# Will this change to a Trainium2 kernel pass its check?

The kernel runs 3 model parts in a row (persimmon, moonl, qwen317) on the 8 cores of one Trainium2 chip. It is written with Tile and Bass and kept as a source tree under src/, which a build step joins into one file. The check builds it, runs it in the instruction-level simulator with the race detector on, and compares the outputs with a reference. The source before the change passes.

## The change

~~~diff
--- a/src/common/fold.py
+++ b/src/common/fold.py
@@ -11,8 +11,8 @@
         hold(pe, bank.free)
         if bias:
             pe.matmul(bank.f32[:rows, :], bias[0][:, :rows], bias[1][:, cut], start=True, stop=False)
-        for j, tile in enumerate(received):
-            first, ends = not bias and j == 0, j == len(received) - 1
+        for at, (j, tile) in enumerate(received):
+            first, ends = not bias and at == 0, at == len(received) - 1
             last = pe.matmul(bank.f32[:rows, :], adder(job, j, rows), tile[:, cut], start=first, stop=ends)
         full = job.P.tick(last)
         hold(dve, full)
--- a/src/moonl/middle.py
+++ b/src/moonl/middle.py
@@ -8,7 +8,7 @@
     received = [getattr(m, f"recv{t}") for t in HALVES[half]]
     job.touch(x, res)
     hold(job.dve, *job.tail_marks[half])
-    marks, read = fold(job, [r[:, :WIDTH] for r in received], n, WIDTH, banks, x[:n, :], res[:])
+    marks, read = fold(job, [(j, r[:, :WIDTH]) for j, r in enumerate(received)], n, WIDTH, banks, x[:n, :], res[:])
     job.result(received, [read])
     return norm(job, half, res[:], marks, m.middle_normed)
 
--- a/src/moonl/tail.py
+++ b/src/moonl/tail.py
@@ -1,13 +1,15 @@
 from src.common.fold import fold
 from src.common.order import hold
 from src.moonl.config import HALVES, WIDTH, rows
-def rows_out(job, half, banks):
+def rows_out(job, half, banks, only=None):
     m, n = job.mem, rows(half)
     out, res = getattr(m, f"yrows{half}"), getattr(m, f"res2{half}")
-    received = [getattr(m, f"recv{t}")[:, :WIDTH] for t in HALVES[half]]
+    tiles = [t for t in HALVES[half] if only in (None, t)]
+    received = [getattr(m, f"recv{t}") for t in tiles]
+    places = [(t - HALVES[half][0], r[:, :WIDTH]) for t, r in zip(tiles, received)]
     job.touch(res)
-    marks, read = fold(job, received, n, WIDTH, banks, res[:], out[:n, :])
-    job.result([out, *(getattr(m, f"recv{t}") for t in HALVES[half])], [*marks, read])
+    marks, read = fold(job, places, n, WIDTH, banks, res[:], out[:n, :])
+    job.result([out, *received], [*marks, read])
 def pages(job, tiles):
     m = job.mem
     return [(getattr(m, f"leaf{t}"), getattr(m, f"yrows{t // 3}")[16 * (t % 3) : 16 * (t % 3) + 16, :]) for t in tiles]
--- a/src/persimmon/middle.py
+++ b/src/persimmon/middle.py
@@ -15,7 +15,7 @@
     hold(job.pe, job.bias_row_marks[0], job.ones_ready)
     hold(dve, *own)
     bias = m.ones[0:1, :], m.bias_rows[0:1, :]
-    marks, read = fold(job, received, ROWS, WIDTH, banks, rows, res, bias)
+    marks, read = fold(job, list(enumerate(received)), ROWS, WIDTH, banks, rows, res, bias)
     hold(dve, *marks)
     parts = [res[:, 512 * i : 512 * i + 512] for i in range(4)]
     mean, scale, ready = layer_stats(job, parts, EPS, m.room2[:ROWS, :])
--- a/src/persimmon/plan.py
+++ b/src/persimmon/plan.py
@@ -49,7 +49,7 @@
         put(f"relu{i}", (128, 384), F32, 151552 + 1536 * i, (3, 4))
     attend.place(mem, "p_", 173056, (1, 2))
     for i in range(3):
-        put(f"send{i}", (128, 2048), BF16, 181248 + 4096 * i, (1, 11))
+        put(f"send{i}", (128, 2048), BF16, 181248 + 4096 * i, (1, 10))
     put("flipped0", (128, 16, 48), BF16, 193536, (0, 4))
     put("flipped1", (128, 16, 48), BF16, 195072, (0, 4))
     put("rows0", (48, 2048), BF16, 196608, (0, 11))
--- a/src/persimmon/tail.py
+++ b/src/persimmon/tail.py
@@ -9,7 +9,7 @@
     job.touch(res, m.ones, m.bias_rows)
     hold(job.pe, job.bias_row_marks[1], job.ones_ready)
     bias = m.ones[32:33, :], m.bias_rows[32:33, :]
-    marks, read = fold(job, received, ROWS, WIDTH, banks, res, rows, bias)
+    marks, read = fold(job, list(enumerate(received)), ROWS, WIDTH, banks, res, rows, bias)
     job.result([rows, *received], [*marks, read])
     return marks
 def pages(job):
--- a/src/qwen317/finish.py
+++ b/src/qwen317/finish.py
@@ -9,9 +9,13 @@
     weights = lambda g, cut: m.wo3[:, g, cut]
     copies, _ = partial_sums(job, banks, rows, GROUP, weights, WIDTH, out, (mixed, job.wo3_mark), SEQUENCES)
     job.result([m.y3], copies)
+    return copies
+def keep_own(job, received):
+    job.touch(job.mem.y3)
+    job.result([received], [job.V.tick(job.dve.tensor_copy(received[:SEQUENCES, :], job.mem.y3[:]))])
 def total(job, received, banks):
     m = job.mem
     job.touch(m.x3)
-    marks, read = fold(job, [received], SEQUENCES, WIDTH, banks, m.x3[:], m.y3[:])
-    job.result([m.y3, received], [*marks, read])
+    marks, read = fold(job, [(0, received)], SEQUENCES, WIDTH, banks, m.x3[:], m.y2[:])
+    job.result([m.y2, received], [*marks, read])
 
--- a/src/qwen317/plan.py
+++ b/src/qwen317/plan.py
@@ -21,6 +21,7 @@
     put("pick", (32, 2), F32, 209248, (8, 11))
     put("x3", (16, 2048), BF16, 173056, (11, 11))
     put("h3", (16, 2048), BF16, 122880, (11, 11))
+    put("y2", (16, 2048), BF16, 193536 - 4096, (11, 11))
     put("y3", (16, 2048), BF16, 126976, (11, 11))
     put("h3T", (128, 16, 32), BF16, 131072, (11, 11))
     put("qk3", (32, 2, 128), F32, 132096, (11, 11))
--- a/src/schedule.py
+++ b/src/schedule.py
@@ -1,5 +1,5 @@
 from src.common.attend import advance, finish
-from src.common.warm import keep
+from src.common.order import hold
 from src.moonl import attention as m_attention
 from src.moonl import config as m_config
 from src.moonl import enter as m_enter
@@ -201,28 +201,36 @@
                 copies, _ = m_mlp.down(job, t, rows, banks, gate_up.ready)
                 job.result([rows], copies)
             x.scatter(narrow(received[t]), narrow(rows))
-    down(4, 3, 0)
+    down(4, 3)
+    with job.section():
+        m_tail.rows_out(job, 1, m.ring(6, 7), only=4)
+    x.stack_rows(narrow(received[5]), m.yrows1[16:32, :])
+    down(0, 1)
+    with job.section():
+        normed = q_enter.pick(job, m.recv5, q_banks)
+    down(2)
     with job.section():
         m_tail.rows_out(job, 1, m.ring(6, 7))
-    x.stack_rows(narrow(received[5]), m.yrows1[16:32, :])
-    down(1, 2)
     x.to_first(m_tail.pages(job, (3, 4)))
     with job.section():
-        normed = q_enter.pick(job, m.recv5, q_banks)
-    with job.section():
+        q_enter.flip(job, normed, flip_bank)
+        q_project.project(job, m.banks[5])
         m_tail.rows_out(job, 0, m.ring(6, 7))
     x.to_first(m_tail.pages(job, range(3)))
     with job.section():
-        keep(job, m.banks[5], 4)
-        q_enter.flip(job, normed, flip_bank)
-        q_project.project(job, m.banks[5])
         scored = q_attend.scores(job, m.banks[6], flip_bank)
         softened = q_attend.soften(job, m.banks[6], scored)
         mixed = q_attend.values(job, m.banks[7], flip_bank, softened)
-        q_finish.product(job, mixed, q_banks, m.y3)
-    x.stack_rows(m.recv4[:], m.y3[:])
+        copies = q_finish.product(job, mixed, q_banks, m.y3)
+        hold(job.dve, *copies)
+        q_finish.keep_own(job, m.recv4)
+    x.to_first([(m.recv4, m.y3[:])])
+    with job.tc.If(job.rank < 1):
+        x.store(job.outs[1], m_tail.pages(job, range(5)), range(5))
     with job.section():
         q_finish.total(job, m.recv4, q_banks)
+    with job.tc.If(job.rank < 1):
+        job.sp.dma_start(job.outs[2][:, :], m.y2[:])
 def run(job):
     p_plan.place(job.mem)
     m_plan.place(job.mem)
@@ -236,7 +244,4 @@
             persimmon_attention_up(job, own, steps)
             gate_up = moonl_attention(job, *persimmon_down_moonl_entry(job))
             moonl_down_qwen317(job, gate_up)
-            with job.tc.If(job.rank < 1):
-                x.store(job.outs[1], m_tail.pages(job, range(5)), range(5))
-                job.sp.dma_start(job.outs[2][:, :], m.y3[:])
 
~~~

## Review

The diff reorders the last phase of src/schedule.py and replaces stack_rows of m.recv4 with to_first plus a local keep_own copy. This read, from that hunk, asks which sections, exchanges and down calls stand in the current source from around line 165 to the end, and what the reordered calls follow.

~~~text
$ cat -n src/schedule.py | sed -n '165,243p'
165	            q_prepare.clear(job, [attention.read])
166	            job.key_marks = [None] * 8
167	            q_prepare.flip_keys(job, range(8), m.ring(2, 3))
168	            own, _ = m_enter.flip(job, 0, m.middle_normed, normed, "moonl_g_m", (m.banks[4], m.banks[5]))
169	        x.gather(m.tokens0[:], own[:])
170	        with job.section():
171	            normed = m_middle.norm_rows(job, 1, m.ring(0, 1))
172	            q_prepare.flip_keys(job, range(8, 16), m.ring(2, 3))
173	        gate_up = m_mlp.GateUp(job)
174	        with job.section():
175	            own, _ = m_enter.flip(job, 1, m.middle_normed, normed, "moonl_g_m", (m.banks[4], m.banks[5]))
176	        x.gather(m.tokens1[:], own[:])
177	        x.to_first(p_tail.pages(job))
178	        with job.tc.If(job.rank < 1):
179	            x.store(job.outs[0], p_tail.pages(job), range(6))
180	        job.act.preload_act_table_set("silu_and_others")
181	        for half in range(2):
182	            with job.section():
183	                full = gate_up.blocks(half, range(m_config.HIDDEN_BLOCKS))
184	                job.result([getattr(m, f"tokens{half}")], [full])
185	                if half:
186	                    q_plan.load_values(job, [full])
187	                    job.act.preload_act_table_set("natural_log_exp_and_others")
188	                else:
189	                    q_plan.load_weights(job, [projected])
190	                    q_prepare.tables(job)
191	    return gate_up
192	def moonl_down_qwen317(job, gate_up):
193	    m, x = job.mem, job.exchange
194	    received = numbered(m, "recv", range(6))
195	    narrow = lambda t: t[:, : m_config.WIDTH]
196	    banks, q_banks, flip_bank = m.ring(0, 1, 2, 3), m.ring(0, 1, 2, 3), m.banks[4]
197	    def down(*tiles):
198	        for t in tiles:
199	            rows = sender(job)(t)
200	            with job.section():
201	                copies, _ = m_mlp.down(job, t, rows, banks, gate_up.ready)
202	                job.result([rows], copies)
203	            x.scatter(narrow(received[t]), narrow(rows))
204	    down(4, 3, 0)
205	    with job.section():
206	        m_tail.rows_out(job, 1, m.ring(6, 7))
207	    x.stack_rows(narrow(received[5]), m.yrows1[16:32, :])
208	    down(1, 2)
209	    x.to_first(m_tail.pages(job, (3, 4)))
210	    with job.section():
211	        normed = q_enter.pick(job, m.recv5, q_banks)
212	    with job.section():
213	        m_tail.rows_out(job, 0, m.ring(6, 7))
214	    x.to_first(m_tail.pages(job, range(3)))
215	    with job.section():
216	        keep(job, m.banks[5], 4)
217	        q_enter.flip(job, normed, flip_bank)
218	        q_project.project(job, m.banks[5])
219	        scored = q_attend.scores(job, m.banks[6], flip_bank)
220	        softened = q_attend.soften(job, m.banks[6], scored)
221	        mixed = q_attend.values(job, m.banks[7], flip_bank, softened)
222	        q_finish.product(job, mixed, q_banks, m.y3)
223	    x.stack_rows(m.recv4[:], m.y3[:])
224	    with job.section():
225	        q_finish.total(job, m.recv4, q_banks)
226	def run(job):
227	    p_plan.place(job.mem)
228	    m_plan.place(job.mem)
229	    q_plan.place(job.mem)
230	    m, x = job.mem, job.exchange
231	    gathers = [m.gathered0, m.gathered1, m.tokens0, m.tokens1, m.latent0, m.latent1]
232	    pages = numbered(m, "page", range(6)) + numbered(m, "leaf", range(5))
233	    with job.tc.manual_schedule():
234	        own, steps = persimmon_opening(job)
235	        with x.block([t[:] for t in numbered(m, "recv", range(6)) + gathers + pages], sends=35):
236	            persimmon_attention_up(job, own, steps)
237	            gate_up = moonl_attention(job, *persimmon_down_moonl_entry(job))
238	            moonl_down_qwen317(job, gate_up)
239	            with job.tc.If(job.rank < 1):
240	                x.store(job.outs[1], m_tail.pages(job, range(5)), range(5))
241	                job.sp.dma_start(job.outs[2][:, :], m.y3[:])
~~~

The lines showed the order at 204-225: down, rows_out, stack_rows at 207 and 223, to_first at 209 and 214, with block taking sends=35 at 235. This read of the exchange that job.exchange suggests asks how to_first, stack_rows, scatter, store and block send, count and wait.

~~~text
$ cat -n src/common/exchange.py | sed -n '1,80p'
1	from contextlib import contextmanager
2	from concourse import mybir
3	from concourse.replica_groups import get_cc_xor_peer_info
4	CORES = 8
5	ALL = [list(range(CORES))]
6	class Exchange:
7	    def __init__(self, job):
8	        self.job, self.call, self.used = job, None, 0
9	    @contextmanager
10	    def block(self, buffers, sends):
11	        with self.job.tc.collective(replica_groups=ALL, sems=sends, shared_outs=buffers) as self.call:
12	            self.used = 0
13	            yield
14	    def send(self, dst, src, **pattern):
15	        sem = self.call.sems[self.used]
16	        self.used += 1
17	        count = self.call.remote_dma_broadcast_einops(dst, src, remote_sem=sem, **pattern)
18	        self.call.wait_inc(sem, count, acquire=[dst])
19	    def scatter(self, dst, src):
20	        self.send(dst, src, rearrange="R (S i) n -> S (R i) n")
21	    def gather(self, dst, src):
22	        self.send(dst, src, repeat="R p k i -> S p R k i")
23	    def stack_rows(self, dst, src):
24	        self.send(dst, src, repeat="R p n -> S (R p) n")
25	    def to_first(self, pages):
26	        sem = self.call.sems[self.used]
27	        self.used += 1
28	        for arm in self.job.tc.SwitchCoreId([mybir.EngineType.Pool], n=128):
29	            rank = arm.logical % CORES
30	            first = arm.logical - rank
31	            if rank:
32	                peer = get_cc_xor_peer_info(arm.logical, rank)
33	                to = dict(pid=peer.peer_pid, routing_id=peer.peer_routing_id, dma_engine_mask=peer.peer_dma_mask)
34	                for page, rows in pages:
35	                    self.call.remote_dma(page[16 * rank : 16 * rank + 16, :], rows, remote_sem=sem, **to)
36	            else:
37	                masks = [get_cc_xor_peer_info(first + r, r).peer_dma_mask for r in range(1, CORES)]
38	                count = len(pages) * sum(m.bit_count() for m in masks)
39	                self.call.wait_inc(sem, count, acquire=[page[:] for page, _ in pages])
40	    def store(self, out, pages, tiles):
41	        for t, (page, rows) in zip(tiles, pages):
42	            self.job.sp.dma_start(out[128 * t : 128 * t + 16, :], rows)
43	            self.job.sp.dma_start(out[128 * t + 16 : 128 * t + 128, :], page[16:, :])
~~~

Lines 26-39 showed that ranks above 0 send into bands of rank 0's page and only rank 0 calls wait_inc, while stack_rows and scatter call wait_inc everywhere. From call.remote_dma at 35 and tc.collective at 11: where does the library define these?

~~~text
$ grep -rnE 'def (remote_dma|remote_dma_broadcast_einops|wait_inc|collective)\b|shared_outs|class .*Collective' lib/concourse
(library or docs, not printed)
~~~

The grep pointed to lib/concourse/tile.py line 603 for the collective context, line 692 for shared_outs and line 727 for wait_inc. Starting there: does the collective make a sender wait for the receiver's reads of an out buffer, or is the handshake only at entry?

~~~text
$ cat -n lib/concourse/tile.py | sed -n '603,682p'
(library or docs, not printed)
~~~

The same grep pointed to lib/concourse/tile.py line 1108 for remote_dma, which ranks above 0 use in to_first. Which waits does a remote_dma carry, on the sender's own tiles and on the receiver's bytes?

~~~text
$ cat -n lib/concourse/tile.py | sed -n '1104,1165p'
(library or docs, not printed)
~~~

Next, from the diff's send, recv and section names: where are send, sender, HALVES, section, touch and result set and used?

~~~text
$ grep -rnE '\bsend(er|\{|[0-9])|def (section|touch|result|hold|tick|numbered|ring|place|put)\b|HALVES|"recv|f"recv|yrows|f"page|f"leaf|"y3"' src
src/qwen317/plan.py:10:def place(mem):
src/qwen317/plan.py:24:    put("y3", (16, 2048), BF16, 126976, (11, 11))
src/moonl/config.py:5:HALVES = ((0, 1, 2), (3, 4))
src/moonl/config.py:9:    return 16 * len(HALVES[half])
src/moonl/tail.py:3:from src.moonl.config import HALVES, WIDTH, rows
src/moonl/tail.py:6:    out, res = getattr(m, f"yrows{half}"), getattr(m, f"res2{half}")
src/moonl/tail.py:7:    received = [getattr(m, f"recv{t}")[:, :WIDTH] for t in HALVES[half]]
src/moonl/tail.py:10:    job.result([out, *(getattr(m, f"recv{t}") for t in HALVES[half])], [*marks, read])
src/moonl/tail.py:13:    return [(getattr(m, f"leaf{t}"), getattr(m, f"yrows{t // 3}")[16 * (t % 3) : 16 * (t % 3) + 16, :]) for t in tiles]
src/moonl/mlp.py:4:from src.moonl.config import BLOCKS, HALVES, HIDDEN_BLOCKS, WIDTH
src/moonl/mlp.py:13:        tokens, tiles = getattr(m, f"tokens{half}"), HALVES[half]
src/moonl/project.py:4:from src.moonl.config import BLOCKS, HALVES, HEADS, LATENT_BLOCKS, PLAIN, SCALE, TILES
src/moonl/project.py:32:        job, pe, width = self.job, self.job.pe, 128 * len(HALVES[half])
src/moonl/project.py:40:        for t in HALVES[half]:
src/moonl/project.py:44:        tokens, tiles = getattr(m, f"tokens{half}"), HALVES[half]
src/moonl/project.py:76:        job, m, dve, tiles = self.job, self.job.mem, self.job.dve, HALVES[half]
src/moonl/project.py:87:        job, m, pe, dve, act, tiles = self.job, self.job.mem, self.job.pe, self.job.dve, self.job.act, HALVES[half]
src/moonl/plan.py:15:def place(mem):
src/moonl/plan.py:53:    put("yrows0", (48, 1536), BF16, 103424, (10, 11))
src/moonl/plan.py:54:    put("yrows1", (32, 1536), BF16, 177152, (10, 11))
src/moonl/plan.py:56:        put(f"leaf{t}", (128, 1536), BF16, 90112 + 3072 * (t - 3) if t > 2 else 139264 + 3072 * t, (10, 11) if t > 2 else (11, 11))
src/moonl/middle.py:3:from src.moonl.config import HALVES, WIDTH, rows
src/moonl/middle.py:8:    received = [getattr(m, f"recv{t}") for t in HALVES[half]]
src/schedule.py:23:def numbered(m, name, numbers):
src/schedule.py:25:def sender(job):
src/schedule.py:26:    return lambda tile: getattr(job.mem, f"send{tile % 3}")
src/schedule.py:41:        steps = p_attention.begin(job).tiles(range(6), sender(job))
src/schedule.py:58:    received = numbered(m, "recv", range(6))
src/schedule.py:94:    received = numbered(m, "recv", range(6))
src/schedule.py:101:            rows = sender(job)(t)
src/schedule.py:134:        steps = attention.tiles(range(5), sender(job))
src/schedule.py:152:    received = numbered(m, "recv", range(5))
src/schedule.py:194:    received = numbered(m, "recv", range(6))
src/schedule.py:199:            rows = sender(job)(t)
src/schedule.py:207:    x.stack_rows(narrow(received[5]), m.yrows1[16:32, :])
src/schedule.py:235:        with x.block([t[:] for t in numbered(m, "recv", range(6)) + gathers + pages], sends=35):
src/common/arena.py:19:    def place(self, name, shape, dtype, at, phases):
src/common/arena.py:32:    def ring(self, *numbers):
src/common/order.py:8:    def tick(self, inst):
src/common/order.py:12:def hold(engine, *marks):
(54 lines in all)
~~~

The output gave moonl HALVES (0, 1, 2) and (3, 4), yrows1 at src/moonl/plan.py:54, and src/common/arena.py:19 for place, but not section, touch or result. From job.section in the diff: which file and lines define section, touch and result, and who calls touch?

~~~text
$ grep -rnE 'section|touch\b|result\(self|tile_critical|class Job|SimpleNamespace' src/common
src/common/flip.py:6:    job.touch(job.mem.table16)
src/common/flip.py:10:        job.touch(bank.pair)
src/common/products.py:9:        job.touch(bank.pair)
src/common/warm.py:4:        job.touch(job.mem.table16, bank.pair)
src/common/tables.py:17:    job.touch(m.table32, m.table16)
src/common/tables.py:31:    job.touch(m.vec_rows)
src/common/tables.py:41:    job.touch(m.vec_rows, m.vec_cols, bank.pair)
src/common/fold.py:7:    job.touch(job.mem.table16)
src/common/fold.py:10:        job.touch(bank.pair)
src/common/job.py:6:class Job:
src/common/job.py:13:        self.early, self.late = tc.alloc_semaphore("section_open"), tc.alloc_semaphore("section_result")
src/common/job.py:19:    def section(self):
src/common/job.py:21:        with self.tc.tile_critical(done=self.done):
src/common/job.py:27:    def touch(self, *tensors):
src/common/job.py:32:    def result(self, tensors, marks):
src/common/attend.py:58:        job.touch(u.pair, job.mem.table16, *self.view.operands[0])
src/common/attend.py:71:        job.touch(u.pair, self.room, u.probs.t)
src/common/attend.py:85:        job.touch(u.bank.pair, self.room, u.probs.t, job.mem.table16)
src/common/attend.py:94:        job.touch(u.flips.t, self.mix_bank.pair, u.bank.pair, *view.operands[1])
src/common/attend.py:107:        job.touch(slot.t, self.mix_bank.pair)
src/common/attend.py:115:        job.touch(bank.pair, slot.t, out, *view.operands[2])
src/common/norms.py:6:    job.touch(job.mem.eps)
src/common/norms.py:11:    job.touch(job.mem.eps)
~~~

The grep pointed to src/common/job.py lines 19, 21, 27 and 32, with section built on tile_critical. Reading them: what does touch list early, and what does result leave for tiles that were never touched, such as yrows1 and y2?

~~~text
$ cat -n src/common/job.py | sed -n '1,50p'
1	from contextlib import contextmanager
2	from src.common.arena import Arena
3	from src.common.exchange import Exchange
4	from src.common.order import Clock, hold
5	from src.common.stream import Stream
6	class Job:
7	    def __init__(self, tc, ins, outs):
8	        self.tc, self.nc, self.ins, self.outs = tc, tc.nc, ins, outs
9	        nc = tc.nc
10	        self.pe, self.dve, self.act, self.pool, self.sp = nc.tensor, nc.vector, nc.scalar, nc.gpsimd, nc.sync
11	        self.P, self.V, self.A, self.G = (Clock(tc, f"{n}_count") for n in ("pe", "dve", "act", "pool"))
12	        self.mem = Arena(nc)
13	        self.early, self.late = tc.alloc_semaphore("section_open"), tc.alloc_semaphore("section_result")
14	        self.stream = Stream(self, depth=12)
15	        self.exchange = Exchange(self)
16	        self.rank, self.rank_on_act = self.sp.partition_id(), self.act.partition_id()
17	        self.done, self.results = None, []
18	    @contextmanager
19	    def section(self):
20	        self.done, self.results = {(self.early, 1): [], (self.late, 1): []}, []
21	        with self.tc.tile_critical(done=self.done):
22	            self.pe.nop().then_inc(self.early, 1)
23	            yield
24	            hold(self.pool, *self.results)
25	            self.pool.nop().then_inc(self.late, 1)
26	        self.done = None
27	    def touch(self, *tensors):
28	        listed = self.done[self.early, 1]
29	        for t in tensors:
30	            if all(t.name != x.name for x in listed):
31	                listed.append(t[:])
32	    def result(self, tensors, marks):
33	        self.done[self.late, 1] += [t[:] for t in tensors]
34	        self.results += marks
~~~

Section opens a tile_critical whose done comes from job.done, as src/common/job.py:21 showed. The diff changes fold's loop: which engine reads the received tiles in src/common/fold.py, and which marks and touches order that read and the write of out?

~~~text
$ cat -n src/common/fold.py | sed -n '1,40p'
1	from concourse import mybir
2	from src.common.order import hold
3	from src.common.tables import adder
4	Op = mybir.AluOpType
5	def fold(job, received, rows, width, banks, base, out, bias=None):
6	    pe, dve, marks = job.pe, job.dve, []
7	    job.touch(job.mem.table16)
8	    for n in range(width // 512):
9	        bank, cut = banks.next(), slice(512 * n, 512 * n + 512)
10	        job.touch(bank.pair)
11	        hold(pe, bank.free)
12	        if bias:
13	            pe.matmul(bank.f32[:rows, :], bias[0][:, :rows], bias[1][:, cut], start=True, stop=False)
14	        for j, tile in enumerate(received):
15	            first, ends = not bias and j == 0, j == len(received) - 1
16	            last = pe.matmul(bank.f32[:rows, :], adder(job, j, rows), tile[:, cut], start=first, stop=ends)
17	        full = job.P.tick(last)
18	        hold(dve, full)
19	        bank.free = job.V.tick(dve.tensor_tensor(out[:, cut], bank.f32[:rows, :], base[:, cut], Op.add))
20	        marks.append(bank.free)
21	    return marks, full
~~~

Fold showed PE matmuls reading received and DVE writing out; job.py listed touched tiles early and results late. The diff moves q_enter.pick ahead of down(2), and x3, h3 and y2 lie in phase 11. Which moonl tiles that down(2) may still need share 173056, 122880 or 189440?

~~~text
$ cat -n src/moonl/plan.py | sed -n '15,62p'
15	def place(mem):
16	    put = mem.place
17	    put("tokens0", (128, 8, 12, 48), BF16, 24576, (5, 9))
18	    put("tokens1", (128, 8, 12, 32), BF16, 33792, (5, 9))
19	    put("latent0", (128, 8, 4, 48), BF16, 39936, (5, 7))
20	    put("latent1", (128, 8, 4, 32), BF16, 43008, (5, 7))
21	    put("v2", (128, 5, 256), BF16, 45056, (7, 8))
22	    put("krT", (128, 5, 128), BF16, 47616, (7, 8))
23	    put("wq2", (128, 12, 384), BF16, 49152, (1, 7))
24	    put("wkv", (128, 12, 448), BF16, 58368, (1, 7))
25	    put("wlift", (128, 3, 512), BF16, 69120, (1, 7))
26	    put("wgu", (128, 12, 1024), BF16, 73728, (5, 9))
27	    put("wo2", (128, 2, 1536), BF16, 98304, (5, 8))
28	    put("wdn2", (128, 4, 1536), BF16, 139264, (7, 10))
29	    put("qnT", (128, 2, 5, 128), BF16, 151552, (7, 8))
30	    put("knT", (128, 2, 5, 128), BF16, 154112, (7, 8))
31	    put("hid2T", (128, 4, 5, 128), BF16, 151552, (9, 10))
32	    put("res20", (48, 1536), F32, 156672, (8, 11))
33	    put("res21", (32, 1536), F32, 164864, (8, 11))
34	    attend.place(mem, "m_", 173056, (8, 8))
35	    put("own0", (128, 12, 48), BF16, 193536, (5, 10))
36	    put("ownlat0", (128, 4, 48), BF16, 194688, (5, 10))
37	    put("own1", (128, 12, 32), BF16, 195072, (5, 10))
38	    put("ownlat1", (128, 4, 32), BF16, 195840, (5, 10))
39	    put("entry_normed", (48, 1536), BF16, 156672, (6, 7))
40	    put("middle_normed", (48, 1536), BF16, 130048, (8, 9))
41	    put("lat32", (48, 128), F32, 104448, (5, 7))
42	    put("latn", (48, 512), BF16, 104960, (5, 7))
43	    put("room3", (128, 8), F32, 210816, (5, 11))
44	    put("own_angles", (48, 2, 2, 32), BF16, 210848, (1, 7))
45	    put("angles2", (128, 2, 5, 32), BF16, 211104, (1, 7))
46	    put("odd_flag", (128, 1), F32, 211744, (0, 8))
47	    put("qrT", (128, 5, 128), BF16, 122880, (7, 8))
48	    put("wide_angles", (128, 2, 5, 128), BF16, 176896, (5, 7))
49	    put("latp", (128, 3, 5, 128), BF16, 173056, (7, 7))
50	    put("qt", (128, 384), F32, 135424, (7, 7))
51	    put("qx", (128, 384), F32, 136960, (7, 7))
52	    put("qraw", (128, 384), BF16, 138496, (7, 7))
53	    put("yrows0", (48, 1536), BF16, 103424, (10, 11))
54	    put("yrows1", (32, 1536), BF16, 177152, (10, 11))
55	    for t in range(5):
56	        put(f"leaf{t}", (128, 1536), BF16, 90112 + 3072 * (t - 3) if t > 2 else 139264 + 3072 * t, (10, 11) if t > 2 else (11, 11))
57	    for i in range(2):
58	        put(f"turn2_{i}", (128, 5, 128), F32, 124160 + 2560 * i, (7, 7))
59	        put(f"silu{i}", (128, 384), F32, 134144 + 1536 * i, (9, 9))
60	def load_projections(job, after):
61	    m, ins, load = job.mem, job.ins, job.stream.load
62	    job.touch(m.wq2, m.wkv, m.wlift, m.angles2, m.own_angles, m.odd_flag)
~~~

From the q_enter.pick name in the diff and the import style of schedule.py, the file is likely src/qwen317/enter.py: which tiles does pick read, write and touch?

~~~text
$ cat -n src/qwen317/enter.py | sed -n '1,45p'
1	from concourse import mybir
2	from src.common.norms import inverse_root
3	from src.common.order import hold
4	from src.common.tables import column
5	from src.qwen317.config import BLOCKS, EPS, GROUP, SEQUENCES, SOURCE, WIDTH
6	Op, Act = mybir.AluOpType, mybir.ActivationFunctionType
7	def pick(job, stacked, banks):
8	    m, pe, act, dve, n = job.mem, job.pe, job.act, job.dve, SEQUENCES
9	    job.touch(m.x3, m.h3, m.stats3, m.table16)
10	    copies = []
11	    for i in range(3):
12	        bank, cut = banks.next(), slice(512 * i, 512 * i + 512)
13	        job.touch(bank.pair)
14	        hold(pe, bank.free)
15	        chosen = job.ident[:, n * SOURCE : n * SOURCE + n]
16	        read = job.P.tick(pe.matmul(bank.f32[:n, :], chosen, stacked[:, cut], start=True, stop=True))
17	        hold(dve, read)
18	        bank.free = job.V.tick(dve.tensor_copy(m.x3[:, cut], bank.f32[:n, :]))
19	        copies.append(bank.free)
20	        if i == 0:
21	            bank.free = job.V.tick(dve.tensor_copy(m.x3[:, 1536:], bank.f32[:n, :]))
22	            copies.append(bank.free)
23	    hold(act, *copies)
24	    squared = job.A.tick(act.activation(m.h3[:], m.x3[:], Act.Square, accum_out=m.stats3[:n, 0:1]))
25	    scaled = inverse_root(job, m.stats3[:n, 1:2], m.stats3[:n, 0:1], 1.0 / WIDTH, EPS, squared)
26	    hold(dve, scaled)
27	    job.result([stacked], [read])
28	    return job.V.tick(dve.tensor_scalar(m.h3[:], m.x3[:], m.stats3[:n, 1:2], None, Op.mult))
29	def flip(job, normed, bank):
30	    m, pe, dve, n = job.mem, job.pe, job.dve, SEQUENCES
31	    job.touch(m.h3, m.h3T, m.table16, m.vec_cols, bank.pair)
32	    hold(pe, normed, bank.free)
33	    for k in range(BLOCKS):
34	        last = pe.transpose(bank.b16[:, n * k : n * k + n], m.h3[:, 128 * k : 128 * k + 128], job.ident[:n, :n])
35	    hold(dve, job.P.tick(last))
36	    at = job.vec_first["qwen317_g_a"]
37	    gain = m.vec_cols[:, at : at + BLOCKS].unsqueeze(2).broadcast_to([128, BLOCKS, n])
38	    src = bank.b16[:, : n * BLOCKS].rearrange("p (k i) -> p k i", k=BLOCKS)
39	    for g in range(GROUP):
40	        dst = m.h3T[:].rearrange("p k (b g) -> p k b g", g=GROUP)[:, :, :, g]
41	        bank.free = job.h3_ready = job.V.tick(dve.tensor_tensor(dst, src, gain, Op.mult))
~~~

wdn2, hid2T, x3 and h3 occupy separate bytes, so pick does not overwrite down(2)'s operands there. The recv4 rereading remains, as do yrows1 and y2. From the remote_dma and tile_critical lines: do the docs say what orders a remote write against receiver reads, and how done tiles wait?

~~~text
$ grep -rnE 'remote.*(race|overwrit|order|read)|(race|overwrit).*(core|remote|peer)|tile_critical.*done|done=' docs
(library or docs, not printed)
~~~

The docs grep pointed to docs/trainium-docs/programming-models/02-tile.md: line 147 says a tile under several keys finishes once all are reached, which suits y3, while line 180 speaks of races between other cores' transfers and local work that a signal or handshake ran ahead of. It did not show an automatic wait for receiver reads. Does the check report peers' writes into rank 0's recv4 against the second rows_out of half 1?

## Verdict

1. The change sends recv5 after rows_out(only=4), then runs pick, down(2) and a second rows_out of half 1, which folds recv3 and, for the second time, recv4: HALVES[1] is (3, 4) at src/moonl/config.py:5, and PE reads received at fold.py:16.
2. Before, a peer's write of y3 into recv4 came after pick of recv5, and rank 0 sent its recv5 rows after its rows_out of half 1 at schedule.py:205-207. That message ordered the last recv4 read before every peer's write.
3. Now rank 0's recv5 rows leave after the first fold. Its last outgoing message is the scatter of down(2), still ahead of the second fold. In to_first (exchange.py:31-39) ranks above 0 send, rank 0 waits, and nothing returns to them. A peer can reach its y3 send with rank 0's second recv4 read unordered: this hazard should fire.
4. y2 shares 189440 with send2: total writes y2, so Tile likely waits for the send; the second rows_out's write of yrows1 likely waits for the stack_rows read in the same way. Neither wait was read in Tile's code.
5. y3 stands under both keys of the section; 02-tile.md:147 makes it finish at both. The early pick writes x3 and h3, clear of wdn2 and hid2T (plan.py:28, 31).
6. Sends stay at nine in this phase: five scatters, then two and two before, one and three now. Exact placement of recv4 was not read. The recv4 race weighs most.

Forecast: data race.

## The check

~~~text
tile_stack_persimmon_moonl_qwen317.py: 39 modules, 1831 lines
E   concourse.bass_interp.WorkerRaceCondition: Worker process crashed during simulation: 1 (exit code 1)
E   Worker 1 raised bass_rust.RaceCondition: Multi-core race on timed_kernel/recv4_107: prior op issued by core 0, current op issued by core 3 (detected on core 0)
E   WRITE(timed_kernel/recv4_107) without proper synchronization with prior op READ(timed_kernel/recv4_107) which is core 0 PE instruction #1756, but this WRITE is only synchronized with core 0 PE instructions through #1754.
E   Prior Instruction I-5910 :  PE Matmult out=[dt.float32@pair3_set:[[1024, 32], [1, 512]]] in=[dt.bfloat16@timed_kernel/recv4_107_set:[[2048, 128], [1, 512]], dt.bfloat16@timed_kernel/table16_164_set+320:[[560, 128], [1, 32]]] start_tensor_calc=False stop_tensor_calc=True tile_size=(128, 32) tile_position=(0, 0)  update:S[pe_count]++1 layer=timed_kernel
E   Current Instruction I-6833 :  PL RemoteDMAHostgenTriggerAnt wait:S[monotonic_255]>=R[Pool_monotonic_255_cnt] out=[dt.bfloat16@timed_kernel/recv4_107_set+98304:[[2048, 16], [1, 2048]]] in=[dt.bfloat16@timed_kernel/y3_237_set:[[2048, 16], [1, 2048]]] local_sem_update=SyncUpdate(sync_type='semaphore', id=162, ant_name='DMAHOSTGEN3_88', update_mode='sem-add-imm', update_value=16, update_reg=None) dma_engine_masks=[65535] alu_ops=[0] n_srcs=[1] n_dsts=[1] dst_core_ids=[4] dst_routing_ids=[0] dst_write_sems=[120] dst_write_sem_names=['collective_1_88'] src_core_ids=[256] src_read_sems=[256] src_read_sem_names=['']  layer=timed_kernel
E   Prior READ AP: PhysicalAccessPattern(ap=[[2048, 128], [1, 512]], offset=0, dtype=dt.bfloat16, dynamic_ap_info=None, memref='timed_kernel/recv4_107', memsetref='timed_kernel/recv4_107_set', shape_register=None, bass_ap=None)
E   Current WRITE AP: PhysicalAccessPattern(ap=[[2048, 16], [1, 2048]], offset=98304, dtype=dt.bfloat16, dynamic_ap_info=None, memref='timed_kernel/recv4_107', memsetref='timed_kernel/recv4_107_set', shape_register=None, bass_ap=None)
E   Shadow view of prior READ:962
E   Shadow view of current WRITE:916
E   Prior Instruction Traceback:
E     File "test_sim_stack_persimmon_moonl_qwen317.py", line 1161, in test_tile_stack_persimmon_moonl_qwen317
E       _rtest()
E     File "test_sim_stack_persimmon_moonl_qwen317.py", line 867, in test_tile_stack_persimmon_moonl_qwen317
E       _ret = tile_stack_persimmon_moonl_qwen317_kernel(tc, ins, outs)
E     File "src/main.py:9, in tile_stack_persimmon_moonl_qwen317_kernel
E       schedule__run(common_job__Job(tc, ins, outs))
E     File "src/schedule.py:246, in schedule__run
E       schedule__moonl_down_qwen317(job, gate_up)
E     File "src/schedule.py:213, in schedule__moonl_down_qwen317
E       moonl_tail__rows_out(job, 1, m.ring(6, 7))
E     File "src/moonl/tail.py:11, in moonl_tail__rows_out
E       marks, read = common_fold__fold(job, places, n, moonl_config__WIDTH, banks, res[:], out[:n, :])
E     File "src/common/fold.py:16, in common_fold__fold
E       last = pe.matmul(bank.f32[:rows, :], common_tables__adder(job, j, rows), tile[:, cut], start=first, stop=ends)
E   Current Instruction Traceback:
E     File "test_sim_stack_persimmon_moonl_qwen317.py", line 1161, in test_tile_stack_persimmon_moonl_qwen317
E       _rtest()
E     File "test_sim_stack_persimmon_moonl_qwen317.py", line 867, in test_tile_stack_persimmon_moonl_qwen317
E       _ret = tile_stack_persimmon_moonl_qwen317_kernel(tc, ins, outs)
E     File "src/main.py:9, in tile_stack_persimmon_moonl_qwen317_kernel
E       schedule__run(common_job__Job(tc, ins, outs))
E     File "src/schedule.py:246, in schedule__run
E       schedule__moonl_down_qwen317(job, gate_up)
E     File "src/schedule.py:227, in schedule__moonl_down_qwen317
E       x.to_first([(m.recv4, m.y3[:])])
E     File "src/common/exchange.py:35, in to_first
E       self.call.remote_dma(page[16 * rank : 16 * rank + 16, :], rows, remote_sem=sem, **to)
E     File "concourse/tile.py", line 1128, in remote_dma
1 failed
~~~

## Finding the cause

The race report names rank 0's PE read of recv4 from the second rows_out (src/schedule.py:213, fold.py:16) and core 3's to_first write of y3 at src/schedule.py:227, as point 3 of the verdict said. From recv5, which pick reads before down(2): where are the recv and send tiles placed, and how long do they live?

~~~text
$ grep -rnE 'recv|\(1, 11\)|\(0, 11\)|\(1, 10\)|\(11, 11\)|\(10, 11\)' src
src/qwen317/plan.py:13:    put("wqkv3", (128, 16, 512), BF16, 57344, (10, 11))
src/qwen317/plan.py:14:    put("wo3", (128, 2, 2048), BF16, 49152, (10, 11))
src/qwen317/plan.py:15:    put("vcache", (128, 16, 4, 128), BF16, 73728, (10, 11))
src/qwen317/plan.py:22:    put("x3", (16, 2048), BF16, 173056, (11, 11))
src/qwen317/plan.py:23:    put("h3", (16, 2048), BF16, 122880, (11, 11))
src/qwen317/plan.py:24:    put("y2", (16, 2048), BF16, 193536 - 4096, (11, 11))
src/qwen317/plan.py:25:    put("y3", (16, 2048), BF16, 126976, (11, 11))
src/qwen317/plan.py:26:    put("h3T", (128, 16, 32), BF16, 131072, (11, 11))
src/qwen317/plan.py:27:    put("qk3", (32, 2, 128), F32, 132096, (11, 11))
src/qwen317/plan.py:28:    put("v3", (32, 128), F32, 133120, (11, 11))
src/qwen317/plan.py:29:    put("turned3", (32, 2, 128), F32, 133632, (11, 11))
src/qwen317/plan.py:30:    put("crossed3", (32, 2, 128), F32, 134656, (11, 11))
src/qwen317/plan.py:31:    put("junk3", (32, 128), F32, 135680, (11, 11))
src/qwen317/plan.py:32:    put("qkr3", (32, 2, 128), BF16, 136192, (11, 11))
src/qwen317/plan.py:33:    put("stats3", (32, 16), F32, 136704, (11, 11))
src/qwen317/plan.py:34:    put("p3", (32, 512), BF16, 136768, (11, 11))
src/qwen317/plan.py:35:    put("mix3", (32, 128), F32, 137792, (11, 11))
src/qwen317/plan.py:36:    put("mixr3", (32, 128), BF16, 138304, (11, 11))
src/qwen317/plan.py:37:    put("mixT3", (128, 32), BF16, 138560, (11, 11))
src/moonl/tail.py:8:    received = [getattr(m, f"recv{t}") for t in tiles]
src/moonl/plan.py:53:    put("yrows0", (48, 1536), BF16, 103424, (10, 11))
src/moonl/plan.py:54:    put("yrows1", (32, 1536), BF16, 177152, (10, 11))
src/moonl/plan.py:56:        put(f"leaf{t}", (128, 1536), BF16, 90112 + 3072 * (t - 3) if t > 2 else 139264 + 3072 * t, (10, 11) if t > 2 else (11, 11))
src/moonl/middle.py:8:    received = [getattr(m, f"recv{t}") for t in HALVES[half]]
src/schedule.py:58:    received = numbered(m, "recv", range(6))
src/schedule.py:94:    received = numbered(m, "recv", range(6))
src/schedule.py:152:    received = numbered(m, "recv", range(5))
src/schedule.py:194:    received = numbered(m, "recv", range(6))
src/schedule.py:210:        normed = q_enter.pick(job, m.recv5, q_banks)
src/schedule.py:226:        q_finish.keep_own(job, m.recv4)
src/schedule.py:227:    x.to_first([(m.recv4, m.y3[:])])
src/schedule.py:231:        q_finish.total(job, m.recv4, q_banks)
src/schedule.py:243:        with x.block([t[:] for t in numbered(m, "recv", range(6)) + gathers + pages], sends=35):
src/persimmon/tail.py:8:    received = [getattr(m, f"recv{t}") for t in HALVES[half]]
src/persimmon/plan.py:19:        put(f"recv{i}", (128, 2048), BF16, 4096 * i, (1, 11))
src/persimmon/plan.py:52:        put(f"send{i}", (128, 2048), BF16, 181248 + 4096 * i, (1, 10))
src/persimmon/plan.py:55:    put("rows0", (48, 2048), BF16, 196608, (0, 11))
src/persimmon/plan.py:56:    put("rows1", (48, 2048), BF16, 200704, (0, 11))
src/persimmon/plan.py:59:    put("table16", (128, 560), BF16, 204800, (0, 11))
src/persimmon/plan.py:60:    put("vec_cols", (128, 128), F32, 205920, (0, 11))
(44 lines in all)
~~~

This read of the changed section of src/schedule.py, whose lines 213 and 227 the report names, asks for the exact text and order around pick, down(2), to_first and total.

~~~text
$ cat -n src/schedule.py | sed -n '192,247p'
192	def moonl_down_qwen317(job, gate_up):
193	    m, x = job.mem, job.exchange
194	    received = numbered(m, "recv", range(6))
195	    narrow = lambda t: t[:, : m_config.WIDTH]
196	    banks, q_banks, flip_bank = m.ring(0, 1, 2, 3), m.ring(0, 1, 2, 3), m.banks[4]
197	    def down(*tiles):
198	        for t in tiles:
199	            rows = sender(job)(t)
200	            with job.section():
201	                copies, _ = m_mlp.down(job, t, rows, banks, gate_up.ready)
202	                job.result([rows], copies)
203	            x.scatter(narrow(received[t]), narrow(rows))
204	    down(4, 3)
205	    with job.section():
206	        m_tail.rows_out(job, 1, m.ring(6, 7), only=4)
207	    x.stack_rows(narrow(received[5]), m.yrows1[16:32, :])
208	    down(0, 1)
209	    with job.section():
210	        normed = q_enter.pick(job, m.recv5, q_banks)
211	    down(2)
212	    with job.section():
213	        m_tail.rows_out(job, 1, m.ring(6, 7))
214	    x.to_first(m_tail.pages(job, (3, 4)))
215	    with job.section():
216	        q_enter.flip(job, normed, flip_bank)
217	        q_project.project(job, m.banks[5])
218	        m_tail.rows_out(job, 0, m.ring(6, 7))
219	    x.to_first(m_tail.pages(job, range(3)))
220	    with job.section():
221	        scored = q_attend.scores(job, m.banks[6], flip_bank)
222	        softened = q_attend.soften(job, m.banks[6], scored)
223	        mixed = q_attend.values(job, m.banks[7], flip_bank, softened)
224	        copies = q_finish.product(job, mixed, q_banks, m.y3)
225	        hold(job.dve, *copies)
226	        q_finish.keep_own(job, m.recv4)
227	    x.to_first([(m.recv4, m.y3[:])])
228	    with job.tc.If(job.rank < 1):
229	        x.store(job.outs[1], m_tail.pages(job, range(5)), range(5))
230	    with job.section():
231	        q_finish.total(job, m.recv4, q_banks)
232	    with job.tc.If(job.rank < 1):
233	        job.sp.dma_start(job.outs[2][:, :], m.y2[:])
234	def run(job):
235	    p_plan.place(job.mem)
236	    m_plan.place(job.mem)
237	    q_plan.place(job.mem)
238	    m, x = job.mem, job.exchange
239	    gathers = [m.gathered0, m.gathered1, m.tokens0, m.tokens1, m.latent0, m.latent1]
240	    pages = numbered(m, "page", range(6)) + numbered(m, "leaf", range(5))
241	    with job.tc.manual_schedule():
242	        own, steps = persimmon_opening(job)
243	        with x.block([t[:] for t in numbered(m, "recv", range(6)) + gathers + pages], sends=35):
244	            persimmon_attention_up(job, own, steps)
245	            gate_up = moonl_attention(job, *persimmon_down_moonl_entry(job))
246	            moonl_down_qwen317(job, gate_up)
~~~

The grep placed every recv tile at src/persimmon/plan.py:19 as (128, 2048) over phases 1 to 11, and the read showed recv5 used by pick at src/schedule.py:210, ahead of down(2) at 211, while recv4 is read again at 213. Does the check pass when y3 lands in recv5 instead of recv4?

The message names a PE read of recv4 on core 0, from the second rows_out of half 1 (src/schedule.py:213, fold.py:16), and core 3's y3 write into recv4 (src/schedule.py:227, exchange.py:35). Core 3 knows core 0's PE through #1754, while the read is #1756. Rank 0's last message to its peers is the scatter of down(2) at line 211; the second fold comes after it, and to_first sends nothing back. The change set this off by reading recv4 again at line 213 while still landing y3 there. recv5 does not have that late reader: pick reads it on PE at line 210 before the down(2) matmuls, whose copies feed the scatter, and each peer folds that scatter at line 218 before its product.

~~~diff
--- a/src/schedule.py
+++ b/src/schedule.py
@@ -223,12 +223,12 @@
         mixed = q_attend.values(job, m.banks[7], flip_bank, softened)
         copies = q_finish.product(job, mixed, q_banks, m.y3)
         hold(job.dve, *copies)
-        q_finish.keep_own(job, m.recv4)
-    x.to_first([(m.recv4, m.y3[:])])
+        q_finish.keep_own(job, m.recv5)
+    x.to_first([(m.recv5, m.y3[:])])
     with job.tc.If(job.rank < 1):
         x.store(job.outs[1], m_tail.pages(job, range(5)), range(5))
     with job.section():
-        q_finish.total(job, m.recv4, q_banks)
+        q_finish.total(job, m.recv5, q_banks)
     with job.tc.If(job.rank < 1):
         job.sp.dma_start(job.outs[2][:, :], m.y2[:])
 def run(job):
~~~

The race on recv4 should disappear and the check should likely pass, since the down(2) scatter carries rank 0's read of recv5 to each peer before its y3 send. The remaining risk is a second conflict that the first crash hid, such as one on y2 or yrows1.

~~~text
tile_stack_persimmon_moonl_qwen317.py: 39 modules, 1831 lines
Relative error of output 0 in the simulator: 3.856e-03
Relative error of output 1 in the simulator: 5.331e-03
Relative error of output 2 in the simulator: 5.075e-03
1 passed
~~~

The fix was run again with one part left out at a time (lines of the changed kernel):
- src/schedule.py:226: needed; without it: E   concourse.bass_interp.WorkerRaceCondition: Worker process crashed during simulation: 1 (exit code 1)
- src/schedule.py:231: needed; without it: E   AssertionError: relative error 4.350424e-01 > 2e-2 in output 2

## Why

The change still landed y3 in recv4 on rank 0 (src/schedule.py:227), yet recv4 was now read there again by the second rows_out of half 1 (line 213, PE at src/common/fold.py:16). Rank 0's last message to its peers, the scatter of down(2) at line 211, precedes that read, and to_first (src/common/exchange.py:31-39) sends nothing from rank 0. The run raised RaceCondition on recv4: core 3's write was synchronized with core 0's PE only through #1754, the read being #1756. With y3 landing in recv5, which pick reads on PE before down(2), the check passed.

In these runs, y3 landed without a race where rank 0's last earlier read of the landing tile preceded a message its peers used before sending y3, and raced where that read followed rank 0's last message.

Read before the verdict: src/schedule.py:165-243, src/common/exchange.py:1-80, lib/concourse/tile.py:603-682, lib/concourse/tile.py:1104-1165, src/common/job.py:1-50, src/common/fold.py:1-40, src/moonl/plan.py:15-62, src/qwen317/enter.py:1-45.
